# Will this change to a Trainium2 kernel pass its check?

The kernel runs 3 model parts in a row (switch, bloom560, glmedge) on the 8 cores of one Trainium2 chip. It is written with Tile and Bass and kept as a source tree under src/, which a build step joins into one file. The check builds it, runs it in the instruction-level simulator with the race detector on, and compares the outputs with a reference. The source before the change passes.

## The change

~~~diff
--- a/src/bloom560/attention.py
+++ b/src/bloom560/attention.py
@@ -1,16 +1,22 @@
+from src.bloom560.qkv import K, Q, TURNED, V, Projection
 from src.common.arena import BF
 from src.common.kernel import ACTF, ALU
 PHASES = ((0, 0), (1, 0), (0, 1), (1, 1))
 SLOTS = 4
-V = (slice(0, 128), slice(2, 130))
+ALL = (slice(0, 128), slice(2, 130))
 OWN = (slice(0, 64), slice(63, 127))
 SUM = (64, 127)
 class Phase:
-    def __init__(self, k, x, t):
-        self.k, self.x, self.t = k, x, t
+    def __init__(self, k, x, t, projections):
+        self.k, self.x, self.t, self.projections = k, x, t, projections
         self.h, self.c = PHASES[x]
         self.q, self.key = (k.a.qb2, k.a.kb2) if self.h else (k.a.qa2, k.a.ka2)
         self.tiles, self.keys = range(4 * self.c, 4 * self.c + 4), range(4 * self.c + 4)
+    def wait_for(self, *what):
+        for projection in self.projections[: self.c + 1]:
+            for m in what:
+                for counter, tick in projection.ticks[m]:
+                    counter.wait(self.k.nc.tensor, tick)
     def slot(self):
         s = self.t["s1"]
         self.t["s1"] += 1
@@ -20,6 +26,8 @@
         return s, self.k.a.bank(2 * (s % 2), 2)
     def score(self, i):
         k, a, nc = self.k, self.k.a, self.k.nc
+        if i == self.tiles[0]:
+            self.wait_for(Q, K)
         n, (s, out) = 128 * i + 128, self.slot()
         for x in range(0, n, 512):
             last = nc.tensor.matmul(out[:, x : min(n, x + 512)], self.q[:, 128 * i : 128 * i + 128], self.key[:, x : min(n, x + 512)], start=True, stop=True)
@@ -53,6 +61,7 @@
         lo = max(128 * j, 512 * c)
         n = 512 * c + 512 - lo
         if j == 0:
+            self.wait_for(TURNED)
             k.act.wait(nc.tensor, t["rows", self.x])
         if s >= 2:
             k.act.wait(nc.tensor, t["exp", s - 2])
@@ -74,7 +83,7 @@
         for i in range(first, 4 * c + 4):
             out = a.bank(6 + self.x % 2)[:, 128 * (i - 4 * c) : 128 * (i - 4 * c) + 128]
             p = a.pt2[:, s % SLOTS, 128 * (i - first) : 128 * (i - first) + 128]
-            last = nc.tensor.matmul(out, p, a.v2[:, j, V[self.h]], start=j == 0 and i == first, stop=i == j, skip_group_check=True)
+            last = nc.tensor.matmul(out, p, a.v2[:, j, ALL[self.h]], start=j == 0 and i == first, stop=i == j, skip_group_check=True)
         t["mix", s] = t["mixed", self.x] = k.pe(last)
     def finish(self):
         k, a, nc, v, dve, bank = self.k, self.k.a, self.k.nc, self.k.nc.vector, self.k.dve, 6 + self.x % 2
@@ -88,7 +97,7 @@
         k.pe.wait(nc.scalar, k.pe(last))
         mix = a.mix2[64 * self.h : 64 * self.h + 64, :, 64 * self.c : 64 * self.c + 64].rearrange("p s (b j) -> p b s j", b=2)
         self.t["sent", self.x] = k.act(nc.scalar.copy(mix, turned.rearrange("p (b s j) -> p b s j", b=2, s=8)))
-def beside(one, two):
+def beside(one, two, steps={}, tail=()):
     todo = [] if two is None else list(two.keys)
     behind = None
     for i in range(4):
@@ -100,26 +109,35 @@
             if behind is not None:
                 two.mix(behind)
             behind = j
+        if i in steps:
+            steps[i]()
     if one is not None:
         one.terms()
+    if tail:
+        tail[0]()
     if two is not None:
         two.mix(behind)
     if one is not None:
         one.rows()
+    if tail:
+        tail[1]()
     if two is not None:
         two.finish()
-def attention(k, project):
-    nc, t = k.nc, {"s1": 0, "s2": 0}
-    phases = [Phase(k, x, t) for x in range(4)]
-    def wait(ticks):
-        for counter, tick in ticks.values():
-            counter.wait(nc.tensor, tick)
-    wait(project(0))
-    beside(phases[0], None)
-    beside(phases[1], phases[0])
-    phases[1].slot(), phases[1].slot()
-    wait(project(1))
-    beside(phases[2], phases[1])
+def attention(k, loads):
+    t = {"s1": 0, "s2": 0}
+    one, two = Projection(k, 0, (0, 1, 3, 5)), Projection(k, 1, (3, 1, 6, 6))
+    phases = [Phase(k, x, t, (one, two)) for x in range(4)]
+    one.project(K)
+    one.project(Q)
+    one.project(V)
+    beside(phases[0], None, steps={3: one.turn})
+    def keys():
+        two.project(K, one.ticks[K])
+        k.pe.wait(k.nc.sync, k.pe.n)
+        loads()
+    beside(phases[1], phases[0], tail=(keys, lambda: two.project(Q, one.ticks[V])))
+    free = lambda: [(k.act, t["sent", 0])]
+    beside(phases[2], phases[1], steps={1: lambda: two.project(V, free()), 2: two.turn})
     beside(phases[3], phases[2])
     beside(None, phases[3])
 
--- a/src/bloom560/qkv.py
+++ b/src/bloom560/qkv.py
@@ -1,29 +1,32 @@
 from src.bloom560.config import KIN
 from src.common.arena import BF
 from src.common.kernel import ACTF, ALU, chain
-def project(k, c):
-    nc, a, pe, v, s = k.nc, k.a, k.pe, k.nc.vector, k.nc.scalar
-    z = (a.zall2_1 if c else a.zall2_0)[:].rearrange("p r k (b j) -> p k b r j", b=2)
-    cols, t = slice(512 * c, 512 * c + 512), {}
-    ticks = {}
-    for m in (1, 0, 2):
-        bank = a.bank(m)
-        ticks[m] = pe(chain(nc, bank.rearrange("p (b r j) -> p b r j", b=2, r=8), ((a.wqkv2[:, i, m, :], z[:, i, :, :, :]) for i in range(KIN))))
-        rows_a, rows_b = slice(0, 64), slice(64, 128)
-        pe.wait(s, ticks[m])
-        if m == 2:
-            vt_tick = k.act(s.activation(a.vt2[:, cols], bank, ACTF.Identity, bias=a.bias2[:, 2:3]))
-            continue
-        pe.wait(v, ticks[m])
-        tile_a, tile_b, bias, scale = (a.ka2, a.kb2, a.bias2[:, 1:2], 1.0) if m else (a.qa2, a.qb2, a.bias2[:, 0:1], 0.125)
-        first = a.bias2[rows_a, 1:2] if m else a.bias2[rows_a, 3:4]
-        t["kq"[m == 0] + "a"] = k.act, k.act(s.activation(tile_a[rows_a, cols], bank[rows_a, :], ACTF.Identity, bias=first, scale=scale))
-        t["kq"[m == 0] + "b"] = k.dve, k.dve(v.tensor_scalar(tile_b[rows_b, cols], bank[rows_b, :], bias[rows_b, :], scale, op0=ALU.add, op1=ALU.mult))
-    k.act.wait(nc.tensor, vt_tick)
-    vt = a.bank(3, dtype=BF)[:, 0:512]
-    for i in range(4):
-        last = nc.tensor.transpose(vt[:, 128 * i : 128 * i + 128], a.vt2[:, 512 * c + 128 * i : 512 * c + 128 * i + 128], a.ident[:])
-    pe.wait(s, pe(last))
-    t["v"] = k.act, k.act(s.copy(a.v2[:, 4 * c : 4 * c + 4, :].rearrange("p i (h e) -> p i h e", h=2)[:, :, :, 0:64], vt.rearrange("p (i h e) -> p i h e", i=4, h=2)))
-    return t
+Q, K, V, TURNED = range(4)
+class Projection:
+    def __init__(self, k, c, banks):
+        self.k, self.c, self.banks, self.ticks = k, c, banks, {}
+    def project(self, m, free=()):
+        k, a, c, nc, v, s = self.k, self.k.a, self.c, self.k.nc, self.k.nc.vector, self.k.nc.scalar
+        z = (a.zall2_1 if c else a.zall2_0)[:].rearrange("p r k (b j) -> p k b r j", b=2)
+        for counter, tick in free:
+            counter.wait(nc.tensor, tick)
+        cols, bank, head_a, head_b = slice(512 * c, 512 * c + 512), a.bank(self.banks[m]), slice(0, 64), slice(64, 128)
+        k.pe.wait(s, k.pe(chain(nc, bank.rearrange("p (b r j) -> p b r j", b=2, r=8), ((a.wqkv2[:, i, m, :], z[:, i, :, :, :]) for i in range(KIN)))))
+        if m == V:
+            self.ticks[V] = [(k.act, k.act(s.activation(a.vt2[:, cols], bank, ACTF.Identity, bias=a.bias2[:, 2:3])))]
+            return
+        k.pe.wait(v, k.pe.n)
+        tile_a, tile_b, scale, bias_a = (a.ka2, a.kb2, 1.0, a.bias2[:, 1:2]) if m == K else (a.qa2, a.qb2, 0.125, a.bias2[:, 3:4])
+        one = k.act(s.activation(tile_a[head_a, cols], bank[head_a, :], ACTF.Identity, bias=bias_a[head_a, :], scale=scale))
+        two = k.dve(v.tensor_scalar(tile_b[head_b, cols], bank[head_b, :], a.bias2[head_b, m : m + 1], scale, op0=ALU.add, op1=ALU.mult))
+        self.ticks[m] = [(k.act, one), (k.dve, two)]
+    def turn(self):
+        k, a, c, nc = self.k, self.k.a, self.c, self.k.nc
+        k.act.wait(nc.tensor, self.ticks[V][0][1])
+        vt = a.bank(self.banks[TURNED], dtype=BF)[:, 0:512]
+        for i in range(4):
+            last = nc.tensor.transpose(vt[:, 128 * i : 128 * i + 128], a.vt2[:, 512 * c + 128 * i : 512 * c + 128 * i + 128], a.ident[:])
+        k.pe.wait(nc.scalar, k.pe(last))
+        out = a.v2[:, 4 * c : 4 * c + 4, :].rearrange("p i (h e) -> p i h e", h=2)[:, :, :, 0:64]
+        self.ticks[TURNED] = [(k.act, k.act(nc.scalar.copy(out, vt.rearrange("p (i h e) -> p i h e", i=4, h=2))))]
 
--- a/src/bloom560/sections.py
+++ b/src/bloom560/sections.py
@@ -1,4 +1,4 @@
-from src.bloom560 import attention, front, load, mlp, outproj, prepare, qkv
+from src.bloom560 import attention, front, load, mlp, outproj, prepare
 from src.common.norm import LN_EXP
 from src.common.order import finished, section
 from src.common.warm import warm
@@ -19,7 +19,6 @@
         finished(k, k.dve, "z2t")
         prepare.pad(k)
 def attend(k):
-    nc = k.nc
     with section(
         k, "bloom_attention",
         pe="ps ident wqkv2 zall2_0 zall2_1 vt2 qa2 qb2 ka2 kb2 cc2 future pt2 v2 nat2 zeros",
@@ -28,25 +27,21 @@
         pool="strip3 odd3",
     ):
         glm_front.constants(k)
-        def project(c):
-            ticks = qkv.project(k, c)
-            if c:
-                k.pe.wait(nc.sync, k.pe.n)
-                load.load_up(k, (2, 7))
-                load.load_row_biases(k)
-                load.load_down(k, range(2, 5))
-            return ticks
-        warm(k, 3, 20)
-        attention.attention(k, project)
+        def loads():
+            load.load_up(k, (2, 7))
+            load.load_row_biases(k)
+            load.load_down(k, range(2, 6))
+        warm(k, 3, 16)
+        attention.attention(k, loads)
 def feed(k):
     nc = k.nc
     with section(
         k, "bloom_mlp",
         pe="ps zeros ones brow2 ident y0b got2 wo2 z3 h3t hid2 y1b odd3h " + " ".join(f"wu2_{i} wd2_{i}" for i in range(8)),
         act="ps mv2 shift2 z3 h3t gm2f bm2f hid2 cols y1b r3",
-        dve="ps st2 mv2 shift2 z3 h3t gm2f bm2f y1b junk3 r3 odd3 odd3r odd3h x4own strip3 own3 g3 g3f w3g w3u",
+        dve="ps st2 mv2 shift2 z3 h3t gm2f bm2f y1b junk3 r3 odd3 odd3r odd3h strip3 own3 g3 g3f w3g w3u",
     ):
-        late = load.load_down(k, (5, 6, 7))
+        late = load.load_down(k, (6, 7))
         gain = glm_load.load_gain(k)
         warm(k, 2, 12)
         ticks = outproj.project(k)
@@ -58,7 +53,10 @@
         k.pe.wait(nc.sync, k.pe.n)
         glm_load.load_down(k)
         nc.scalar.preload_act_table_set(LN_EXP)
-        glm_mlp.fold(k, loaded)
+        glm_mlp.fold(k, loaded, "gate", range(8))
+        glm_mlp.fold(k, loaded, "up", range(4))
         done = mlp.down(k, gelu, late)
         glm_front.turn(k, *glm_front.round_rows(k, done))
+        finished(k, k.dve, "x4own")
+        glm_mlp.fold(k, loaded, "up", range(4, 8))
 
--- a/src/common/exchange.py
+++ b/src/common/exchange.py
@@ -8,10 +8,14 @@
             inc = cc.remote_dma_broadcast_einops(out, in_, remote_sem=sem, local_sem=cc.sems[-1], **pattern)
             cc.wait_inc(sem, inc, acquire=[out])
             cc.wait_inc(cc.sems[-1], k.nc.gpsimd.remote_dma_broadcast_local_sem_inc, acquire_for_writing=[in_], block_collective=True)
-def to_rank0(k, tile, every, place, store):
+def on_rank0(k, work):
+    for arm in k.tc.SwitchCoreId([mybir.EngineType.SP], n=128):
+        if arm.logical % 8 == 0:
+            work()
+def to_rank0(k, tile, every, place):
     tc = k.tc
     with tc.collective(replica_groups=CORES, shared_outs=[every], sems=1, stream="outputs") as cc:
-        for arm in tc.SwitchCoreId([mybir.EngineType.Pool, mybir.EngineType.SP], n=128):
+        for arm in tc.SwitchCoreId([mybir.EngineType.Pool], n=128):
             rank = arm.logical % 8
             if rank:
                 peer = get_cc_xor_peer_info(arm.logical, rank, node_id_4=arm.node_id_4)
@@ -21,23 +25,23 @@
             cc.wait_entry_barrier(synchronizes=[])
             masks = [get_cc_xor_peer_info(arm.logical ^ r, r, node_id_4=arm.node_id_4).peer_dma_mask for r in range(1, 8)]
             cc.wait_inc(cc.sems[0], sum(mask.bit_count() for mask in masks), acquire=[every])
-            store()
 def rows_to_rank0(k, tile, every, out):
     sync, n = k.nc.sync, tile.shape[1]
     through_hbm = every is None
-    every = every if every is not None else k.nc.dram_tensor(f"{tile.display_name}_all", [8, 128, n], BF)
+    every = k.nc.dram_tensor(f"{tile.display_name}_all", [8, 128, n], BF) if through_hbm else every
     rows = out[:, :].rearrange("(b r j) f -> b j r f", b=4, r=8)
     def store():
         for b in range(4):
             sync.dma_start(out=rows[b, :, 0, :], in_=tile[32 * b : 32 * b + 32, :])
             part = every[1:, 32 * b : 32 * b + 32, :].rearrange("r j f -> j r f") if through_hbm else every[32 * b : 32 * b + 32, 1:, :]
             sync.dma_start(out=rows[b, :, 1:, :], in_=part)
-    place = (lambda rank: every[rank, :, :]) if through_hbm else (lambda rank: every[:, rank, :])
-    to_rank0(k, tile, every[:, :, :], place, store)
+    to_rank0(k, tile, every[:, :, :], (lambda rank: every[rank, :, :]) if through_hbm else (lambda rank: every[:, rank, :]))
+    return store
 def columns_to_rank0(k, tile, every, out):
     n = tile.shape[1]
     def store():
         k.nc.sync.dma_start(out=out[:, 0:n], in_=tile[:])
         k.nc.sync.dma_start(out=out[:, n:], in_=every[:, 1:, :].rearrange("p r f -> p (r f)"))
-    to_rank0(k, tile, every[:], lambda rank: every[:, rank, :], store)
+    to_rank0(k, tile, every[:], lambda rank: every[:, rank, :])
+    on_rank0(k, store)
 
--- a/src/glmedge/mlp.py
+++ b/src/glmedge/mlp.py
@@ -1,20 +1,21 @@
 from src.common.kernel import ACTF, ALU
 from src.glmedge.config import FT, KT
 BANKS = (0, 1, 2, 7)
-def fold(k, loaded):
+def fold(k, loaded, name, tiles):
     a, v, dve = k.a, k.nc.vector, k.dve
-    for ticket in loaded["g"]:
+    if "g" in loaded:
+        for ticket in loaded.pop("g"):
+            v.wait_ge(*ticket)
+        dve.wait(v, dve(v.tensor_copy(a.g3f[:], a.g3[:])))
+    for ticket in loaded.pop(name, ()):
         v.wait_ge(*ticket)
-    dve.wait(v, dve(v.tensor_copy(a.g3f[:], a.g3[:])))
-    for w, name in ((a.w3g, "gate"), (a.w3u, "up")):
-        for ticket in loaded[name]:
-            v.wait_ge(*ticket)
-        for t in range(KT):
-            last = v.tensor_scalar_mul(w[:, 0, t, :], w[:, 0, t, :], a.g3f[:, 0, t : t + 1])
-        dve.wait(v, dve(last))
-        for t in range(KT):
-            last = v.scalar_tensor_tensor(w[:, 0, t, :], w[:, 1, t, :], a.g3f[:, 1, t : t + 1], w[:, 0, t, :], op0=ALU.mult, op1=ALU.add)
-        dve(last)
+    w = a.w3g if name == "gate" else a.w3u
+    for t in tiles:
+        last = v.tensor_scalar_mul(w[:, 0, t, :], w[:, 0, t, :], a.g3f[:, 0, t : t + 1])
+    dve.wait(v, dve(last))
+    for t in tiles:
+        last = v.scalar_tensor_tensor(w[:, 0, t, :], w[:, 1, t, :], a.g3f[:, 1, t : t + 1], w[:, 0, t, :], op0=ALU.mult, op1=ALU.add)
+    dve(last)
 def gate_up(k):
     nc, a, pe, v, s, dve, act = k.nc, k.a, k.pe, k.nc.vector, k.nc.scalar, k.dve, k.act
     hid = a.hid3[:].rearrange("p m t -> p (m t)")
--- a/src/schedule.py
+++ b/src/schedule.py
@@ -1,5 +1,5 @@
 from src.bloom560 import sections as bloom
-from src.common.exchange import columns_to_rank0, exchange, rows_to_rank0
+from src.common.exchange import columns_to_rank0, exchange, on_rank0, rows_to_rank0
 from src.glmedge import sections as glm
 from src.switch import sections as switch
 HEADS, ROWS = "R p S t -> S p R t", "R (S j) a f -> S (R j) a f"
@@ -16,10 +16,11 @@
         exchange(k, [(out[:], a.z2t[:, c, :, :]) for c, out in enumerate((a.zall2_0, a.zall2_1))], repeat="R p k t -> S p R k t")
         bloom.attend(k)
         exchange(k, [(a.got2[:], a.mix2[:])], rearrange=HEADS)
-        rows_to_rank0(k, a.y0b, None, k.outs[0])
+        store_y0 = rows_to_rank0(k, a.y0b, None, k.outs[0])
         bloom.feed(k)
         exchange(k, [(a.x4[:], a.x4own[:])], repeat="R p k m -> S p R k m")
-        rows_to_rank0(k, a.y1b, a.y1all, k.outs[1])
+        store_y1 = rows_to_rank0(k, a.y1b, a.y1all, k.outs[1])
+        on_rank0(k, lambda: (store_y0(), store_y1()))
         glm.feed(k)
         exchange(k, [(a.parts3[:], a.part3[:])], rearrange="R p S f -> S p R f")
         glm.finish(k)
~~~

## Review

The diff splits the projection into pieces interleaved with attention phases, moves the output stores out of the collectives, and splits the fold of weights. Which files does the source tree hold, so that the memory placement and the section code can be found?

~~~text
$ wc -l src/*
    1 src/NAME
  124 src/bloom560/attention.py
    4 src/bloom560/config.py
   22 src/bloom560/front.py
   36 src/bloom560/load.py
   35 src/bloom560/mlp.py
   47 src/bloom560/outproj.py
   23 src/bloom560/plan.py
   63 src/bloom560/prepare.py
   28 src/bloom560/qkv.py
   63 src/bloom560/sections.py
  206 src/build.py
   35 src/common/arena.py
   16 src/common/columns.py
   44 src/common/constants.py
   42 src/common/exchange.py
   25 src/common/kernel.py
   16 src/common/norm.py
   32 src/common/order.py
   21 src/common/stream.py
    3 src/common/warm.py
    3 src/glmedge/config.py
   41 src/glmedge/front.py
   13 src/glmedge/load.py
   54 src/glmedge/mlp.py
   15 src/glmedge/plan.py
   17 src/glmedge/sections.py
   29 src/main.py
   26 src/schedule.py
  103 src/switch/attention.py
   12 src/switch/combine.py
    6 src/switch/config.py
   69 src/switch/experts.py
   44 src/switch/front.py
   23 src/switch/load.py
   47 src/switch/outproj.py
   38 src/switch/plan.py
   59 src/switch/qkv.py
   75 src/switch/route.py
  102 src/switch/sections.py
 1662 total
~~~

The listing named src/bloom560/sections.py with 63 lines. Which tiles does each section declare per engine before the change?

~~~text
$ cat -n src/bloom560/sections.py | sed -n '1,63p'
1	from src.bloom560 import attention, front, load, mlp, outproj, prepare, qkv
2	from src.common.norm import LN_EXP
3	from src.common.order import finished, section
4	from src.common.warm import warm
5	from src.glmedge import front as glm_front
6	from src.glmedge import load as glm_load
7	from src.glmedge import mlp as glm_mlp
8	from src.switch import combine
9	def begin(k):
10	    with section(
11	        k, "bloom_norm",
12	        pe="ps comb back_in ident z2 vrows wraw2 ba2 wext2 bx2 zeros",
13	        act="ps y0b mv2 z2t",
14	        dve="ps y0b st2 mv2 z2 cols bias2 qa2 qb2 ka2 kb2 v2",
15	    ):
16	        prepare.biases(k)
17	        warm(k, 6, 6)
18	        front.norm(k, *combine.combine(k))
19	        finished(k, k.dve, "z2t")
20	        prepare.pad(k)
21	def attend(k):
22	    nc = k.nc
23	    with section(
24	        k, "bloom_attention",
25	        pe="ps ident wqkv2 zall2_0 zall2_1 vt2 qa2 qb2 ka2 kb2 cc2 future pt2 v2 nat2 zeros",
26	        act="ps bias2 qa2 ka2 qb2 vt2 v2 slr2 pt2 mix2",
27	        dve="ps bias2 qb2 kb2 alibi2 negm2 slr2 cc2 rec2 nat2",
28	        pool="strip3 odd3",
29	    ):
30	        glm_front.constants(k)
31	        def project(c):
32	            ticks = qkv.project(k, c)
33	            if c:
34	                k.pe.wait(nc.sync, k.pe.n)
35	                load.load_up(k, (2, 7))
36	                load.load_row_biases(k)
37	                load.load_down(k, range(2, 5))
38	            return ticks
39	        warm(k, 3, 20)
40	        attention.attention(k, project)
41	def feed(k):
42	    nc = k.nc
43	    with section(
44	        k, "bloom_mlp",
45	        pe="ps zeros ones brow2 ident y0b got2 wo2 z3 h3t hid2 y1b odd3h " + " ".join(f"wu2_{i} wd2_{i}" for i in range(8)),
46	        act="ps mv2 shift2 z3 h3t gm2f bm2f hid2 cols y1b r3",
47	        dve="ps st2 mv2 shift2 z3 h3t gm2f bm2f y1b junk3 r3 odd3 odd3r odd3h x4own strip3 own3 g3 g3f w3g w3u",
48	    ):
49	        late = load.load_down(k, (5, 6, 7))
50	        gain = glm_load.load_gain(k)
51	        warm(k, 2, 12)
52	        ticks = outproj.project(k)
53	        k.pe.wait(nc.sync, ticks[1])
54	        loaded = glm_load.load_gate_up(k) | {"g": gain}
55	        ready = outproj.norm(k, ticks)
56	        glm_front.own_rows(k)
57	        gelu = mlp.up(k, ready)
58	        k.pe.wait(nc.sync, k.pe.n)
59	        glm_load.load_down(k)
60	        nc.scalar.preload_act_table_set(LN_EXP)
61	        glm_mlp.fold(k, loaded)
62	        done = mlp.down(k, gelu, late)
63	        glm_front.turn(k, *glm_front.round_rows(k, done))
~~~

The change now loads a sixth down tile during attention, so the placement matters. Where does src/common/arena.py put tiles?

~~~text
$ cat -n src/common/arena.py | sed -n '1,35p'
1	from concourse import mybir
2	BF, F32, I32 = mybir.dt.bfloat16, mybir.dt.float32, mybir.dt.int32
3	SIZE = {BF: 2, F32: 4, I32: 4}
4	BYTES = 210_944
5	W0 = 0
6	WD2, WU2, WO2, WQ2 = 0, 65_536, 131_072, 147_456
7	A0 = 158_208
8	C0 = 206_848
9	def nbytes(free, dtype):
10	    n = SIZE[dtype]
11	    for x in free:
12	        n *= x
13	    return n
14	class Arena:
15	    def __init__(self, tc, *plans):
16	        nc = tc.nc
17	        nc.alloc_sbuf_tensor("arena", [128, BYTES], mybir.dt.uint8)
18	        base = nc.sbuf_base - BYTES
19	        self.plan = {}
20	        for plan in plans:
21	            for name, (offset, free, dtype) in plan.items():
22	                assert name not in self.plan and offset % 32 == 0 and offset + nbytes(free, dtype) <= BYTES, name
23	                self.plan[name] = (offset, free, dtype)
24	                setattr(self, name, nc.alloc_sbuf_tensor_at(name, [128, *free], dtype, offset=base + offset))
25	        self.ps = nc.alloc_psum_tensor("ps", [128, 4096], F32)
26	    def bank(self, b, n=1, dtype=F32):
27	        view = self.ps[:, 512 * b : 512 * (b + n)]
28	        return view if dtype == F32 else view.bitcast(dtype)
29	def stack(base, *items, end=BYTES):
30	    plan, at = {}, base
31	    for name, free, dtype in items:
32	        plan[name] = (at, free, dtype)
33	        at += -(-nbytes(free, dtype) // 32) * 32
34	    assert at <= end, (items[-1][0], at, end)
35	    return plan
~~~

The lines of src/bloom560/sections.py showed load_down with range(2, 5) in attend and (5, 6, 7) in feed. Which tiles of the bloom plan have fixed places and which bytes do they share?

~~~text
$ cat -n src/bloom560/plan.py | sed -n '1,23p'
1	from src.common.arena import A0, BF, F32, W0, WD2, WO2, WQ2, WU2, stack
2	PLAN = {
3	    **{f"wd2_{c}": (WD2 + 8192 * c, [4, 1024], BF) for c in range(8)},
4	    **{f"wu2_{c}": (WU2 + 8192 * c, [4096], BF) for c in range(8)},
5	    **stack(WO2, ("wo2", [8, 1024], BF)),
6	    **stack(WQ2, ("wraw2", [3, 6, 128], BF), ("wqkv2", [6, 3, 128], BF), end=A0),
7	    **stack(WU2 + 16_384, ("wext2", [3, 6, 128], BF), end=WU2 + 21_504),
8	    **stack(W0 + 57_344, ("alibi2", [2, 1024], F32), end=WU2),
9	    **stack(
10	        A0,
11	        ("y0b", [768], BF), ("z2", [768], BF), ("z2t", [2, 6, 64], BF), ("qa2", [1024], BF), ("ka2", [1024], BF), ("qb2", [1024], BF), ("kb2", [1024], BF),
12	        ("vt2", [1024], BF), ("v2", [8, 130], BF), ("pt2", [4, 512], BF), ("nat2", [4, 64], BF), end=A0 + 22_016,
13	    ),
14	    **stack(A0 + 22_016, ("zall2_0", [8, 6, 64], BF), ("zall2_1", [8, 6, 64], BF), ("mix2", [8, 128], BF), ("got2", [8, 128], BF)),
15	    **stack(A0 + 22_016, ("hid2", [32, 128], BF), ("h3t", [8, 128], BF), ("z3", [1024], BF)),
16	    **stack(A0 + 38_944, ("y1b", [1024], BF), ("brow2", [2, 1024], BF), end=A0 + 45_088),
17	    **stack(
18	        A0 + 47_136,
19	        ("slope2", [2], BF), ("ga2", [6], BF), ("ba2", [6], BF), ("gx2", [6], BF), ("bx2", [6], BF), ("ga2f", [6], F32), ("gx2f", [6], F32),
20	        ("gm2", [8], BF), ("bm2", [8], BF), ("gm2f", [8], F32), ("bm2f", [8], F32), ("slr2", [2, 8], F32), ("negm2", [2, 8], F32),
21	        ("cc2", [2, 8, 2], BF), ("rec2", [8], F32), ("bias2", [4], F32), ("st2", [4, 6], F32), ("mv2", [2], F32), ("shift2", [1], F32), end=A0 + 48_160,
22	    ),
23	}
~~~

The lines of src/bloom560/plan.py place y0b first at A0 and alibi2 at W0 plus 57344, the bytes of wd2_7, while wd2_5 begins at 40960. Which offsets do the glmedge tiles w3g, w3u, odd3, strip3, x4own and others take?

~~~text
$ cat -n src/glmedge/plan.py | sed -n '1,15p'
1	from src.common.arena import A0, BF, F32, WO2, WU2, stack
2	PLAN = {
3	    **stack(WO2, ("w3g", [2, 8, 768], BF), ("w3u", [2, 8, 768], BF), end=A0 + 22_016),
4	    **stack(WU2, ("wd3", [6, 2048], BF)),
5	    **stack(A0 + 22_016, ("part3", [8, 256], BF), ("parts3", [8, 256], BF)),
6	    **stack(WU2 + 24_576, ("y2all", [8, 256], BF), ("y1all", [8, 1024], BF)),
7	    **stack(A0 + 30_208, ("hid3", [6, 128], BF), ("gate3", [768], F32), ("y2b", [256], BF), ("junk3", [512], BF), ("x4own", [8, 16], BF), end=A0 + 38_400),
8	    **stack(A0 + 45_088, ("x4", [8, 8, 16], BF)),
9	    **stack(
10	        A0 + 38_400,
11	        ("own3", [128], BF), ("odd3", [16], BF), ("odd3r", [16], F32), ("odd3h", [2, 16], BF), ("r3", [2], F32), ("g3", [2, 8], BF), ("g3f", [2, 8], F32),
12	        end=A0 + 38_944,
13	    ),
14	    **stack(A0 + 48_160, ("strip3", [240], BF)),
15	}
~~~

The plans put y0b at A0, inside w3u. Does load_gate_up in src/glmedge/load.py write w3u over those bytes during bloom.feed?

~~~text
$ cat -n src/glmedge/load.py | sed -n '1,13p'
1	def load_gain(k):
2	    st, a, g = k.stream, k.a, k.ins["glmedge_g_m"]
3	    return [st.load(a.g3, a.g3[:, h, :], g[1024 * h : 1024 * h + 1024].rearrange("(p k) -> p k", p=128)) for h in range(2)]
4	def load_gate_up(k):
5	    st, a, got = k.stream, k.a, {}
6	    for name, tile in (("gate", a.w3g), ("up", a.w3u)):
7	        w = k.ins[f"glmedge_w_{name}"][:, :].rearrange("(h p k) f -> h p k f", h=2, p=128)
8	        got[name] = [st.load(tile, tile[:, h, :, :], w[h, :, :, :]) for h in range(2)]
9	    return got
10	def load_down(k):
11	    w = k.ins["glmedge_w_down"][:, :].rearrange("(k p) f -> p k f", p=128)
12	    for i in range(0, 6, 2):
13	        k.stream.load(k.a.wd3, k.a.wd3[:, i : i + 2, :], w[:, i : i + 2, :])
~~~

The diff drops chunk 5 from the late table. How does down in src/bloom560/mlp.py look up late chunks?

~~~text
$ cat -n src/bloom560/mlp.py | sed -n '1,35p'
1	from src.bloom560.config import FT, KT
2	from src.bloom560.outproj import HALVES, row_bias
3	from src.common.columns import turned
4	from src.common.kernel import ACTF
5	def up(k, ready):
6	    nc, a, pe, act, s = k.nc, k.a, k.pe, k.act, k.nc.scalar
7	    ticks = []
8	    for g in range(FT // 4):
9	        bank = a.bank(3 + g % 4)
10	        if g >= 4:
11	            act.wait(nc.tensor, ticks[g - 4])
12	        for m in range(4 * g, 4 * g + 4):
13	            for t in range(KT):
14	                if g == 0:
15	                    ready[t][0].wait(nc.tensor, ready[t][1])
16	                w = getattr(a, f"wu2_{t}")
17	                last = nc.tensor.matmul(bank[:, 128 * (m % 4) : 128 * (m % 4) + 128], w[:, 128 * m : 128 * m + 128], a.h3t[:, t, :], start=t == 0, stop=t == KT - 1)
18	        pe.wait(s, pe(last))
19	        for m in range(4 * g, 4 * g + 4):
20	            last = s.activation(a.hid2[:, m, :], bank[:, 128 * (m % 4) : 128 * (m % 4) + 128], ACTF.Gelu_apprx_tanh, bias=turned(a, "bloom560_b_up", m))
21	        ticks.append(act(last))
22	    return ticks
23	def down(k, ticks, late):
24	    nc, a = k.nc, k.a
25	    done = []
26	    for lo, hi in HALVES:
27	        row_bias(k, 1, lo)
28	        for m in range(FT):
29	            k.act.wait(nc.tensor, ticks[m // 4])
30	            if lo == 0 and m % 4 == 0 and m // 4 in late:
31	                nc.tensor.wait_ge(*late[m // 4])
32	            w = getattr(a, f"wd2_{m // 4}")
33	            last = nc.tensor.matmul(a.ps[:, lo:hi], a.hid2[:, m, :], w[:, m % 4, lo:hi], start=False, stop=m == FT - 1, skip_group_check=True)
34	        done.append(k.pe(last))
35	    return done
~~~

The store that rows_to_rank0 now returns reads y0b from SBUF, where w3u may lie by then. Where in the library does the simulator or Tile report a read of memory that is unwritten or belongs by now to another tensor?

~~~text
$ grep -rnE '[Uu]ninit|overwritten|another tensor|stale|different tensor|clobber|unwritten' lib/concourse
(library or docs, not printed)
~~~

The lines of src/glmedge/load.py show line 8 loading w3u, over the bytes of y0b, and the grep shows lib/concourse/timeline_sim.py line 176 naming a check of uninitialized reads. Where does the library track which tensor last wrote a byte?

~~~text
$ grep -rnE 'check_uninitialized_reads|uninitialized_read|other tensor|now holds|last writ(er|ten by)|wrong tensor|freed tensor|tensor.*ownership|owner of (the|these) bytes' lib/concourse
(library or docs, not printed)
~~~

What do the docs pages say of a read from memory that a different tensor has taken over, whether by Tile at the build or by the simulator at the run?

~~~text
$ grep -rnE 'uninit|unwritten|another tensor|overlap|reuse|reclaim' docs
(library or docs, not printed)
~~~

The greps pointed to lib/concourse/bass_interp_rust.pyi lines 453 to 465 and 1170, and docs/trainium-docs/programming-models/02-tile.md line 154. Does the simulator raise on bytes last written through another tensor by default?

~~~text
$ cat -n lib/concourse/bass_interp_rust.pyi | sed -n '448,470p'
(library or docs, not printed)
~~~

The grep of docs pointed to docs/trainium-docs/programming-models/02-tile.md line 154 on aliases. What does the page say of the order Tile gives to accesses of y0b and w3u as aliases, and would it refuse a late read?

~~~text
$ cat -n docs/trainium-docs/programming-models/02-tile.md | sed -n '144,180p'
(library or docs, not printed)
~~~

By the simulator stub, a read that finds another tensor's bytes raises by default. Does the check on core 0 stop at the y0b store?

## Verdict

1. The change interleaves projections with attention, loads wd2_5 earlier, splits fold, and issues the y0 store after bloom.feed.
2. Before, to_rank0 line 24 ran the store inside the collective at schedule.py line 19, ahead of bloom.feed at line 20. Reads of y0b thus preceded feed's writes.
3. Now rank 0 reads y0b[32b:32b+32, :] in on_rank0, behind feed and the y1 collective.
4. Placement: y0b starts at A0 = 158208 and takes 768 x 2 = 1536 bytes, to 159744. w3g starts at 131072 and takes 2 x 8 x 768 x 2 = 24576, so w3u covers 155648 to 180224, including y0b. Feed's load_gate_up (glmedge/load.py line 8) fills w3u and fold multiplies into it.
5. If two tensors get common bytes from alloc_sbuf_tensor_at and carry different names, Tile orders their accesses outside the body of a done= section and at its edges (02-tile.md line 154), so the late store waits for those writes: likely neither refusal nor race. The simulator raises by default on bytes last written through another tensor (bass_interp_rust.pyi lines 461-463).
6. wd2_5 (40960 to 49152) misses alibi2 at 57344; mlp.down line 30 skips the wait for chunks absent from late.
7. The bank of warm remains open. The y0b read weighs most: bad read on core 0.

Forecast: bad read.

## The check

~~~text
tile_stack_switch_bloom560_glmedge.py: 38 modules, 1520 lines
E   concourse.bass_interp.WorkerFailure: Worker process crashed during simulation: 1 (exit code 1)
E   Worker 1 raised RuntimeError: Attempt to read data for sbuf tensor timed_kernel/y0b_191 (id: 104) accessed memory that's potentially conflicting with
E     - timed_kernel/w3u_231 (debug: Some(OpDebugInfo(OpDebugInfoData { op_name: None, tensorizer_id: None, filename: Some("tile_stack_switch_bloom560_glmedge.py"), lineno: Some(27), bass_funcname: Some("common_arena__Arena.__init__"), kernel_name: Some("test_tile_stack_switch_bloom560_glmedge:timed_kernel"), 
E    [len(self.mem_ids) = 163]
E   caused by RuntimeError: in instruction I-3091: OpDebugInfo(OpDebugInfoData { op_name: None, tensorizer_id: None, filename: Some("tile_stack_switch_bloom560_glmedge.py"), lineno: Some(155), bass_funcname: Some("common_exchange__rows_to_rank0.<locals>.store"), kernel_name: Some("test_tile_stack_switch_bloom560_glmedge:timed_kernel"), 
1 failed
~~~

## Finding the cause

The verdict came out as bad read: worker 1, core 0, reads y0b in store at line 155 of the joined file, over w3u. A cure could send core 0's own rows early and defer only received rows. What does wait_inc in lib/concourse/tile.py, at line 727, order for later accesses of acquired buffers?

~~~text
$ cat -n lib/concourse/tile.py | sed -n '727,800p'
(library or docs, not printed)
~~~

The failure names y0b and w3u alone, so the received rows in the HBM tensor remain unjudged by that run. How does the changed src/common/exchange.py read now, line by line?

~~~text
$ cat -n src/common/exchange.py | sed -n '1,50p'
1	from concourse import mybir
2	from concourse.replica_groups import get_cc_xor_peer_info
3	from src.common.arena import BF
4	from src.common.kernel import CORES
5	def exchange(k, parts, **pattern):
6	    with k.tc.collective(replica_groups=CORES, shared_outs=[out for out, _ in parts], sems=len(parts) + 1) as cc:
7	        for (out, in_), sem in zip(parts, cc.sems):
8	            inc = cc.remote_dma_broadcast_einops(out, in_, remote_sem=sem, local_sem=cc.sems[-1], **pattern)
9	            cc.wait_inc(sem, inc, acquire=[out])
10	            cc.wait_inc(cc.sems[-1], k.nc.gpsimd.remote_dma_broadcast_local_sem_inc, acquire_for_writing=[in_], block_collective=True)
11	def on_rank0(k, work):
12	    for arm in k.tc.SwitchCoreId([mybir.EngineType.SP], n=128):
13	        if arm.logical % 8 == 0:
14	            work()
15	def to_rank0(k, tile, every, place):
16	    tc = k.tc
17	    with tc.collective(replica_groups=CORES, shared_outs=[every], sems=1, stream="outputs") as cc:
18	        for arm in tc.SwitchCoreId([mybir.EngineType.Pool], n=128):
19	            rank = arm.logical % 8
20	            if rank:
21	                peer = get_cc_xor_peer_info(arm.logical, rank, node_id_4=arm.node_id_4)
22	                route = dict(pid=peer.peer_pid, routing_id=peer.peer_routing_id, dma_engine_mask=peer.peer_dma_mask)
23	                cc.remote_dma(place(rank), tile[:], remote_sem=cc.sems[0], **route)
24	                continue
25	            cc.wait_entry_barrier(synchronizes=[])
26	            masks = [get_cc_xor_peer_info(arm.logical ^ r, r, node_id_4=arm.node_id_4).peer_dma_mask for r in range(1, 8)]
27	            cc.wait_inc(cc.sems[0], sum(mask.bit_count() for mask in masks), acquire=[every])
28	def rows_to_rank0(k, tile, every, out):
29	    sync, n = k.nc.sync, tile.shape[1]
30	    through_hbm = every is None
31	    every = k.nc.dram_tensor(f"{tile.display_name}_all", [8, 128, n], BF) if through_hbm else every
32	    rows = out[:, :].rearrange("(b r j) f -> b j r f", b=4, r=8)
33	    def store():
34	        for b in range(4):
35	            sync.dma_start(out=rows[b, :, 0, :], in_=tile[32 * b : 32 * b + 32, :])
36	            part = every[1:, 32 * b : 32 * b + 32, :].rearrange("r j f -> j r f") if through_hbm else every[32 * b : 32 * b + 32, 1:, :]
37	            sync.dma_start(out=rows[b, :, 1:, :], in_=part)
38	    to_rank0(k, tile, every[:, :, :], (lambda rank: every[rank, :, :]) if through_hbm else (lambda rank: every[:, rank, :]))
39	    return store
40	def columns_to_rank0(k, tile, every, out):
41	    n = tile.shape[1]
42	    def store():
43	        k.nc.sync.dma_start(out=out[:, 0:n], in_=tile[:])
44	        k.nc.sync.dma_start(out=out[:, n:], in_=every[:, 1:, :].rearrange("p r f -> p (r f)"))
45	    to_rank0(k, tile, every[:], lambda rank: every[:, rank, :])
46	    on_rank0(k, store)
~~~

The failure text gave line 155 and instruction I-3091 in the store. Does check.log name any other error, race or conflicting tensor beside y0b and w3u?

~~~text
$ grep -rnE 'conflicting|Race|raised|[Dd]eadlock|- timed_kernel|WARN|warn' check.log
33:RuntimeError: Attempt to read data for sbuf tensor timed_kernel/y0b_191 (id: 104) accessed memory that's potentially conflicting with
50:E   Worker 1 raised RuntimeError: Attempt to read data for sbuf tensor timed_kernel/y0b_191 (id: 104) accessed memory that's potentially conflicting with
51:E     - timed_kernel/w3u_231 (debug: Some(OpDebugInfo(OpDebugInfoData { op_name: None, tensorizer_id: None, filename: Some("tile_stack_switch_bloom560_glmedge.py"), lineno: Some(27), bass_funcname: Some("common_arena__Arena.__init__"), kernel_name: Some("test_tile_stack_switch_bloo
~~~

The wait_inc lines say that later accesses of acquired buffers, also behind the join, wait for the arrivals; src/common/exchange.py lines 33 to 39 return one store holding both copies; the grep of check.log shows y0b and w3u as the named pair. Does the check pass once rank 0's own rows leave before the sends while received rows stay deferred?

The message names a read of y0b that meets w3u, in store from rows_to_rank0 on worker 1, which is core 0. y0b lies at 158208 to 159744, w3u at 155648 to 180224. bloom.feed loads w3u through load_gate_up after outproj has used y0b, and fold rewrites it. The change returns store from rows_to_rank0 and calls store_y0 in src/schedule.py behind bloom.feed and the second move to rank 0. Line 35 of src/common/exchange.py then copies core 0's own rows out of y0b, whose bytes were last written as w3u. Before the change, that copy stood ahead of feed. The received rows lie in an HBM tensor and can wait; the own rows cannot.

~~~diff
--- a/src/common/exchange.py
+++ b/src/common/exchange.py
@@ -30,9 +30,12 @@
     through_hbm = every is None
     every = k.nc.dram_tensor(f"{tile.display_name}_all", [8, 128, n], BF) if through_hbm else every
     rows = out[:, :].rearrange("(b r j) f -> b j r f", b=4, r=8)
+    def own():
+        for b in range(4):
+            sync.dma_start(out=rows[b, :, 0, :], in_=tile[32 * b : 32 * b + 32, :])
+    on_rank0(k, own)
     def store():
         for b in range(4):
-            sync.dma_start(out=rows[b, :, 0, :], in_=tile[32 * b : 32 * b + 32, :])
             part = every[1:, 32 * b : 32 * b + 32, :].rearrange("r j f -> j r f") if through_hbm else every[32 * b : 32 * b + 32, 1:, :]
             sync.dma_start(out=rows[b, :, 1:, :], in_=part)
     to_rank0(k, tile, every[:, :, :], (lambda rank: every[rank, :, :]) if through_hbm else (lambda rank: every[:, rank, :]))
~~~

The check likely passes: core 0 copies its own y0b rows ahead of feed, and the w3u load waits for that copy as for an alias. Received rows still go out behind feed from HBM. The remaining risk is the late wait for the y0 arrivals behind the second collective of the outputs stream.

~~~text
tile_stack_switch_bloom560_glmedge.py: 38 modules, 1523 lines
Relative error of output 0 in the simulator: 4.050e-03
Relative error of output 1 in the simulator: 6.750e-03
Relative error of output 2 in the simulator: 8.001e-03
1 passed
~~~

The fix was run again with one part left out at a time (lines of the changed kernel):
- src/common/exchange.py:33: needed; without it: E   AssertionError: relative error 3.533294e-01 > 2e-2 in output 0
- src/common/exchange.py:35: needed; without it: E   concourse.bass_interp.WorkerFailure: Worker process crashed during simulation: 1 (exit code 1)

## Why

In src/schedule.py the change calls store_y0 behind bloom.feed, yet store in src/common/exchange.py copies core 0's own rows out of y0b. The plans place y0b at bytes 158208 to 159744, inside w3u, which feed loads and folds. The check stopped on worker 1 at a read in store, naming y0b and w3u. With the own rows copied before to_rank0 and only the received rows stored behind feed, it passed. With the late own copy left in store as well, worker 1 crashed again; with the early copy left out, output 0 was wrong. The runs do not separate load from fold as last writer. In these runs, versions that copied core 0's own y0b rows behind bloom.feed failed, while the source before and the fix, which copied them only ahead of it, passed.

Read before the verdict: src/bloom560/sections.py:1-63, src/common/arena.py:1-35, src/bloom560/plan.py:1-23, src/glmedge/plan.py:1-15, src/glmedge/load.py:1-13, src/bloom560/mlp.py:1-35, lib/concourse/bass_interp_rust.pyi:448-470, docs/trainium-docs/programming-models/02-tile.md:144-180.
